# Will this change to a Trainium2 kernel pass its check?

The kernel runs 3 model parts in a row (ast, owsm, falcon3) on the 8 cores of one Trainium2 chip. It is written with Tile and Bass and kept as a source tree under src/, which a build step joins into one file. The check builds it, runs it in the instruction-level simulator with the race detector on, and compares the outputs with a reference. The source before the change passes.

## The change

~~~diff
--- a/src/owsm/config.py
+++ b/src/owsm/config.py
@@ -4,7 +4,7 @@
 GRANTS = (7.4, 6.0, 1.8, 1.3)
 EXCHANGES = ["gather_oa", "gather_ob", "edges", "scatter_o", "oh", "op"]
 TURN_BANKS, UNIT_BANKS, GATE_BANKS, UNIT_TURN_BANKS, BIAS_BANK, ROW_BANK = (4, 5), (2, 3), (0, 1), (6, 7), 7, 6
-CONV_BANKS, LOC_BANKS, ATT_BANKS, MERGE_BANKS = (0, 1), (2, 3), (4, 5), ((6, 7), (0, 1))
+CONV_BANKS, LOC_BANKS, ATT_BANKS, MERGE_BANKS = (0, 1), (2, 3), (0, 1), (6, 7)
 FLIP_BANKS = (2, 3)
 SUM_BANKS, TOTAL_BANKS, UP_BANKS, WARM_BANK = (2, 3), (4, 5), (0, 1, 6, 7), 4
 WARM_NORM, WARM_MLP = 8, 6
--- a/src/owsm/layer.py
+++ b/src/owsm/layer.py
@@ -20,6 +20,7 @@
     return arrived, extended[0], kept
 def branches(s, arrived, extended, kept, made):
     loc = local.run(s, extended, made)
-    att = output.run(s, arrived)
-    return mlp.run(s, merge.run(s, att, loc, kept))
+    both = merge.Merge(s, kept)
+    both.local(loc)
+    return mlp.run(s, both.attention(output.run(s, arrived)))
 
--- a/src/owsm/merge.py
+++ b/src/owsm/merge.py
@@ -1,43 +1,49 @@
+from concourse import mybir
 from src.common.arena import T
 from src.common.tokens import Product, Total
 from src.owsm.config import D, KT, MERGE_BANKS, MERGE_TAPS, SUM_BANKS, TOTAL_BANKS
-ORDER = (1, 0)
-def run(s, att, loc, kept):
-    nc, a = s.nc, s.a
-    ready = {0: att, 1: loc}
-    copied = {}
-    for h in ORDER:
-        s.pe.wait(*ready[h])
-        for b, k0, n in ((MERGE_BANKS[h][0], 0, 6), (MERGE_BANKS[h][1], 6, 2)):
+ALU = mybir.AluOpType
+LAST = 4
+class Merge:
+    def __init__(self, s, kept):
+        self.s, y = s, s.a["y_bf"]
+        self.total = Total(s, TOTAL_BANKS, D // 2)
+        s.pe.wait(*kept)
+        self.total.start("b_merge", [(y, 0, 0, 512)], [(y, 512, 0, 256), (y, 0, 256, 256)])
+        self.product = None
+    def convolve(self, f0, ready):
+        s, nc, a, marks = self.s, self.s.nc, self.s.a, []
+        s.pe.wait(*ready)
+        for i, b in enumerate(MERGE_BANKS):
             s.free.take(s.pe, of=[b])
-            for k in range(k0, k0 + n):
-                f = 8 * h + k
-                out = a.bank(b, T * n)[:, T * (k - k0):T * (k - k0) + T]
-                nc.tensor.matmul(out, a["ident"][:], a["pair"][:, f, 1:T + 1], start=True, stop=False)
+            f = f0 + 4 * i
+            out = a.bank(b, 4 * T).rearrange("p (k t) -> p k t", t=T)
+            for k in range(4):
                 for j in range(MERGE_TAPS):
-                    mm = nc.tensor.matmul(out, a["mtaps"][:, MERGE_TAPS * f + j, :], a["pair"][:, f, j:j + T], start=False, stop=j == MERGE_TAPS - 1)
-            mark = s.pe.step(mm)
-            line, copy = (s.dve, nc.vector.tensor_copy) if n == 6 else (s.act, nc.scalar.copy)
-            line.wait(mark)
-            done = line.step(copy(a["merged"][:, 8 * h + k0:8 * h + k0 + n, :].rearrange("p k t -> p (k t)"), a.bank(b, T * n)))
-            s.free.give(b, done)
-            copied |= {8 * h + k: done for k in range(k0, k0 + n)}
-    total, y = Total(s, TOTAL_BANKS, D // 2), a["y_bf"]
-    s.pe.wait(*kept)
-    total.start("b_merge", [(y, 0, 0, 512)], [(y, 512, 0, 256), (y, 0, 256, 256)])
-    product, order = Product(s, SUM_BANKS, KT), [8 * h + k for h in ORDER for k in range(8)]
-    def add(k, **how):
-        return product.add(lambda lo, n: s.stream.get(f"merge{k // 4}")[:, k % 4, lo:lo + n], a["merged"][:, k, :], **how)
-    for i, k in enumerate(order[:12]):
-        s.pe.wait(copied[k])
-        mm = add(k)
-        if k % 4 == 3:
-            s.stream.done(f"merge{k // 4}", s.pe.step(mm))
-    for b in range(2):
-        for k in order[12:]:
-            s.pe.wait(copied[k])
-            add(k, last=k == order[-1], halves=(b,))
-    s.stream.done(f"merge{order[-1] // 4}", product.marks[1])
-    total.turn("yt", product.copy("yt"), last=True)
-    return total
+                    mm = nc.tensor.matmul(out[:, k, :], a["mtaps"][:, MERGE_TAPS * (f + k) + j, :], a["pair"][:, f + k, j:j + T], start=j == 0, stop=j == MERGE_TAPS - 1)
+            s.dve.wait(s.pe.step(mm), *ready)
+            marks += [s.dve.step(nc.vector.tensor_tensor(a["merged"][:, f:f + 4, :], out, a["pair"][:, f:f + 4, 1:T + 1], ALU.add))] * 4
+            s.free.give(b, marks[-1])
+        return marks
+    def add(self, k, marks, **how):
+        self.s.pe.wait(marks[k % 8])
+        w = self.s.stream.get(f"merge{k // 4}")
+        mm = self.product.add(lambda lo, n: w[:, k % 4, lo:lo + n], self.s.a["merged"][:, k, :], **how)
+        if k % 4 == 3 and not how:
+            self.s.stream.done(f"merge{k // 4}", self.s.pe.step(mm))
+    def local(self, ready):
+        marks = self.convolve(KT, ready)
+        self.product = Product(self.s, SUM_BANKS, KT)
+        for k in range(KT, 2 * KT):
+            self.add(k, marks)
+    def attention(self, ready):
+        marks = self.convolve(0, ready)
+        for k in range(KT - LAST):
+            self.add(k, marks)
+        for b in range(2):
+            for k in range(KT - LAST, KT):
+                self.add(k, marks, last=k == KT - 1, halves=(b,))
+        self.s.stream.done("merge1", self.product.marks[1])
+        self.total.turn("yt", self.product.copy("yt"), last=True)
+        return self.total
 
~~~

## Review

The diff moves the attention banks to (0, 1) and the merge banks to (6, 7). Which lines of src/ name these bank tables, the Product and Total classes, and the free list that hands banks over?

~~~text
$ grep -rnE '_BANKS?\b|free\.(take|give)|Product\(|Total\(|class (Product|Total|Free|Banks)' src
src/schedule.py:27:        s.free.give("y_bf", (s.exchange.sent[self.name], 8))
src/schedule.py:42:        for c, bank in zip(s.cols[1:], ast_config.TURN_BANKS):
src/common/tokens.py:4:class Product:
src/common/tokens.py:7:        s.free.take(s.pe, of=banks)
src/common/tokens.py:19:        s.free.take(s.dve, s.act, of=[name])
src/common/tokens.py:24:            s.free.give(self.banks[b], marks[-1])
src/common/tokens.py:30:        s.free.give("psend", sent)
src/common/tokens.py:32:class Total:
src/common/tokens.py:35:        s.free.take(s.pe, of=banks)
src/common/tokens.py:63:        self.s.free.give(name, self.marks[1])
src/common/tokens.py:68:            s.free.take(s.act, of=[name])
src/common/tokens.py:76:            s.free.give(self.banks[b], mark)
src/common/norm.py:37:    s.free.take(v, of=["xhat"])
src/common/norm.py:48:        s.free.take(pe, of=[b])
src/common/norm.py:54:    s.free.give("xhat", mark)
src/common/warm.py:2:    s.free.take(s.pe, of=[bank])
src/common/feed.py:13:        s.free.give("hmine", free)
src/common/feed.py:17:        s.free.take(s.act, of=["hidt"])
src/common/feed.py:26:                s.free.give(b, active[-1])
src/common/feed.py:28:        s.free.give("hmine", done[-1])
src/common/feed.py:30:        product, part, total = Product(s, self.product_banks, kt), Part(s, self.up_banks[:2], kt), Total(s, self.out_banks, 64 * kt)
src/common/feed.py:43:        s.free.give("hidt", product.marks[1])
src/common/vectors.py:43:        s.free.take(s.pe, of=[bank])
src/common/vectors.py:50:        s.free.give(bank, self.ready)
src/common/fold.py:10:    s.free.take(pe, of=[bank])
src/common/fold.py:18:    s.free.give(bank, done)
src/common/fold.py:22:    s.free.take(pe, of=[bank])
src/common/fold.py:29:    s.free.give(bank, done)
src/common/attention.py:20:        s.free.take(s.pe, of=SCORES[t % 2])
src/common/attention.py:38:            s.free.give(b, self.exp[t] if x.bias is None else self.top[t])
src/common/attention.py:42:        s.free.take(s.pe, of=[b])
src/common/attention.py:51:        s.free.give(b, self.copied[t])
src/common/attention.py:60:            s.free.take(s.pe, of=banks)
src/common/attention.py:78:        s.free.take(s.act, of=[("rootb", g % 2)])
src/common/attention.py:82:            s.free.give(name, done)
src/common/attention.py:106:        s.free.take(s.pe, of=[b])
src/common/attention.py:115:        self.s.free.give(b, self.finish(t, mix, self.small(t, 2)))
src/common/hidden.py:4:    s.free.take(s.pe, of=[bank])
src/owsm/norm.py:4:from src.owsm.config import KT, TURN_BANKS, WARM_BANK, WARM_NORM, XT
src/owsm/norm.py:11:        s.free.give(bank, mark)
(163 lines in all)
~~~

The grep showed that Product and Total live in src/common/tokens.py and take their banks at lines 7 and 35, but its list stops in src/owsm/norm.py, so the owsm users were not all shown. When do Product and Total take and return banks, and does Total hold TOTAL_BANKS from the constructor until turn?

~~~text
$ cat -n src/common/tokens.py | sed -n '1,80p'
1	from concourse import mybir
2	from src.common.arena import T
3	ALU = mybir.AluOpType
4	class Product:
5	    def __init__(self, s, banks, tiles):
6	        self.s, self.banks, self.half, self.fresh, self.marks = s, banks, tiles // 2, [True, True], [None, None]
7	        s.free.take(s.pe, of=banks)
8	    def add(self, weights, rhs, last=False, halves=(0, 1)):
9	        for b in halves:
10	            for j in range(self.half):
11	                out = self.s.a.bank(self.banks[b], self.half * T)[:, T * j:T * j + T]
12	                mm = self.s.nc.tensor.matmul(out, weights(128 * (self.half * b + j), 128), rhs, start=self.fresh[b], stop=last, skip_group_check=True)
13	                self.fresh[b] = False
14	            if last:
15	                self.marks[b] = self.s.pe.step(mm)
16	        return mm
17	    def copy(self, name):
18	        s, n, marks = self.s, self.half, []
19	        s.free.take(s.dve, s.act, of=[name])
20	        for b, line in enumerate((s.dve, s.act)):
21	            line.wait(self.marks[b])
22	            copy = s.nc.vector.tensor_copy if line is s.dve else s.nc.scalar.copy
23	            marks += [line.step(copy(s.a[name][:, n * b:n * b + n, :].rearrange("p m t -> p (m t)"), s.a.bank(self.banks[b], n * T)))] * n
24	            s.free.give(self.banks[b], marks[-1])
25	        return marks
26	class Part(Product):
27	    def send(self, name):
28	        s, n, copied = self.s, 2 * self.half, self.copy("psend")
29	        got, sent = s.exchange.pair(name, s.a["precv"][:, 0:n, :], s.a["psend"][:, 0:n, :], [copied[0], copied[-1]])
30	        s.free.give("psend", sent)
31	        return got
32	class Total:
33	    def __init__(self, s, banks, half):
34	        self.s, self.banks, self.half, self.fresh, self.marks = s, banks, half, [True, True], [None, None]
35	        s.free.take(s.pe, of=banks)
36	    def out(self, b, lo=0, n=None):
37	        return self.s.a.bank(self.banks[b], 512)[0:T, lo:lo + (n or self.half)]
38	    def put(self, b, lhsT, rhs, lo=0, last=False):
39	        mm = self.s.nc.tensor.matmul(self.out(b, lo, rhs.shape[-1]), lhsT, rhs, start=self.fresh[b], stop=last, skip_group_check=True)
40	        self.fresh[b] = False
41	        return mm
42	    def start(self, bias, *parts):
43	        s = self.s
44	        s.pe.wait(s.rows.ready())
45	        for b in range(2):
46	            self.put(b, s.rows.pick(bias, T), s.rows.row(bias, self.half * b, self.half))
47	            for tile, at, lo, n in parts[b]:
48	                self.put(b, s.a["ident"][0:T, 0:T], tile[0:T, at:at + n], lo)
49	    def add(self, terms, last=False):
50	        for b in range(2):
51	            for i, (tokens, weights) in enumerate(terms):
52	                mm = self.put(b, tokens, weights(self.half * b, self.half), last=last and i == len(terms) - 1)
53	            if last:
54	                self.marks[b] = self.s.pe.step(mm)
55	        return mm
56	    def turn(self, name, marks, last=False):
57	        n = self.half // 128
58	        for b in range(2):
59	            for j in range(n):
60	                self.s.pe.wait(marks[n * b + j])
61	                mm = self.put(b, self.s.a[name][:, n * b + j, :], self.s.a["ident"][:], 128 * j, last)
62	            self.marks[b] = self.s.pe.step(mm)
63	        self.s.free.give(name, self.marks[1])
64	    def copy(self, b, name, after):
65	        s, c = self.s, slice(self.half * b, self.half * (b + 1))
66	        s.act.wait(self.marks[b], after)
67	        if b == 0:
68	            s.free.take(s.act, of=[name])
69	        return s.act.step(s.nc.scalar.copy(s.a[name][0:T, c], self.out(b)))
70	    def low(self, kept):
71	        s = self.s
72	        for b in range(2):
73	            c = slice(self.half * b, self.half * (b + 1))
74	            s.dve.wait(kept[b])
75	            mark = s.dve.step(s.nc.vector.tensor_tensor(s.a["xlo"][0:T, c], self.out(b), s.a["xhi"][0:T, c], ALU.subtract))
76	            s.free.give(self.banks[b], mark)
77	        s.residual = [s.a["xhi"], s.a["xlo"]], mark
78	def residual(s, half):
79	    tiles, mark = s.residual
80	    s.pe.wait(mark)
~~~

The lines 35 and 76 answer that Total takes its banks in the constructor and that low returns them, and Product takes its banks at line 7 and returns them in copy. The diff now places output.run between the two product halves on ATT_BANKS (0, 1). Which engines, streams, waits and tiles does the output module use there, and what does it return as ready?

~~~text
$ cat -n src/owsm/output.py | sed -n '1,60p'
1	from src.common import hidden
2	from src.owsm.config import ATT_BANKS, KT, WIN
3	def run(s, arrived):
4	    nc, a = s.nc, s.a
5	    recv = a["recv"][:, 0:672].rearrange("p (r t) -> p r t", r=8)[:, :, 0:WIN]
6	    out = []
7	    for i, b in enumerate(ATT_BANKS):
8	        hidden.open_bank(s, b, "b_o", 512 * i, 4, lambda lo: a["pick"][:, 1, 0:WIN], WIN)
9	    s.pe.wait(arrived)
10	    marks = hidden.add_banks(s, ATT_BANKS, 4, lambda k, m: s.stream.get(f"oo{k // 4}")[:, k % 4, 128 * m:128 * m + 128], [recv[:, k, :] for k in range(KT)], n=WIN)
11	    s.stream.done("oo1", marks[-1])
12	    for i, b in enumerate(ATT_BANKS):
13	        line, copy = ((s.dve, nc.vector.tensor_copy), (s.act, nc.scalar.copy))[i]
14	        line.wait(marks[i])
15	        out.append(line.step(copy(a["pair"][:, 4 * i:4 * i + 4, :].rearrange("p k t -> p (k t)"), a.bank(b, 4 * WIN))))
16	        s.free.give(b, out[-1])
17	    return out
~~~

Lines 5 to 17 answer that output.run waits for arrived on PE, draws the weights oo0 and oo1 from the stream, and copies pair slots 0 to 7 by DVE and ACT with two marks, but only oo1 is reported done. The merge order now interleaves with these weights. In src/common/stream.py, how are slots assigned, loaded and released, and does done need the plan order?

~~~text
$ cat -n src/common/stream.py | sed -n '1,75p'
1	import math
2	from src.common import arena
3	from src.common.order import Loads
4	LANES, SHORT = 6, 2048
5	class Piece:
6	    def __init__(self, name, shape, parts, late=False):
7	        self.name, self.shape, self.parts, self.late = name, shape, parts, late
8	        self.bytes = arena.size(shape, arena.BF)
9	def by_rows(name, src):
10	    k = src.shape[0] // 128
11	    return Piece(name, [128, k, src.shape[1]], [((slice(None), j), src[128 * j:128 * j + 128, :]) for j in range(k)])
12	class Stream:
13	    def __init__(self, tc, sp, pe, touch, pieces):
14	        self.nc, self.sp, self.pe, self.touch, self.pieces = tc.nc, sp, pe, touch, pieces
15	        self.lanes, self.turn = [Loads(tc, f"lane{i}") for i in range(LANES)], 0
16	        self.index = {p.name: i for i, p in enumerate(pieces)}
17	        self.limit, self.at, self.gates, self.marks, self.used, self.tile, self.landed = 0, 0, [], {}, [], {}, {}
18	        at, live, self.todo = arena.RING, [], []
19	        for i, p in enumerate(pieces):
20	            if at + p.bytes > arena.END:
21	                at = arena.RING
22	            p.at, at = at, at + p.bytes
23	            p.need = max((j + 1 for j, q in live if q.at < p.at + p.bytes and p.at < q.at + q.bytes), default=0)
24	            live = [(j, q) for j, q in live if j >= p.need] + [(i, p)]
25	            for where, src in p.parts:
26	                self.todo.append((p, where, src, 2 * math.prod(src.shape)))
27	        self.todo.reverse()
28	    def allow(self, last):
29	        behind = self.index[last] + 1
30	        self.limit = self.at + sum(n for p, _, _, n in self.todo if self.index[p.name] < behind)
31	        self.run()
32	    def grant(self, mb, *marks):
33	        self.gates.append((self.limit, marks))
34	        self.limit += mb * 1e6
35	        self.run()
36	    def run(self):
37	        while self.todo:
38	            p, where, src, n = self.todo[-1]
39	            if self.at + n / 2 > self.limit or p.need > len(self.used):
40	                return
41	            self.todo.pop()
42	            if p.name not in self.tile:
43	                self.tile[p.name], self.landed[p.name] = self.nc.alloc_sbuf_tensor_at("w_" + p.name, p.shape, arena.BF, offset=p.at), {}
44	            lane = self.lanes[self.turn % LANES]
45	            self.sp.wait(lane.all(), *self.used[p.need - 1:p.need] if p.need else ())
46	            while self.gates and self.gates[0][0] <= self.at + n / 2:
47	                self.sp.wait(*self.gates.pop(0)[1])
48	            lane.start(self.nc.sync.dma_start(out=self.touch(self.tile[p.name])[where], in_=src, max_dma_last_dim=SHORT))
49	            self.landed[p.name][lane] = lane.all()
50	            self.turn, self.at = self.turn + 1, self.at + n
51	    def get(self, name, *lines):
52	        assert all(p.name != name for p, _, _, _ in self.todo), name
53	        for line in lines or (self.pe,):
54	            line.wait(*self.landed[name].values())
55	        return self.touch(self.tile[name])
56	    def done(self, name, mark):
57	        last = self.index[name]
58	        for i in range(len(self.used), last + 1):
59	            if i == last or not self.pieces[i].late:
60	                self.marks.setdefault(i, mark)
61	        while len(self.used) in self.marks:
62	            self.used.append(max([self.marks[len(self.used)], *self.used[-1:]], key=lambda m: m[1]))
63	        self.run()
~~~

Lines 56 to 62 answer that done gives the same mark to every earlier piece that is not late and has no mark yet, and at line 45 a later load waits, besides its lane, on the mark kept in used for the ring range it overwrites. The diff reports merge2 and merge3 done in local, ahead of output.run, which reads oo0 and oo1. In what order do the plans list oo0, oo1 and the merge pieces, and which are late?

~~~text
$ grep -rnE 'merge|"oo|oo[01{]|late|RING\b|END\b' src
src/common/arena.py:3:BASE, END = 16512, 229344
src/common/arena.py:22:ATTEND, ATTEND_END = plan([
src/common/arena.py:25:OWSM, OWSM_END = plan([
src/common/arena.py:27:    ("valid", [P, 96], BF), ("pick", [P, 2, 96], BF), ("gated", [P, 8, 82], BF), ("pair", [P, 16, 82], BF), ("merged", [P, 16, T], BF),
src/common/arena.py:29:], ATTEND_END)
src/common/arena.py:33:    plan([("stage", [P, 3, P], BF)], OWSM["gated"][0]), plan([("xall", [P, 5, 768], BF)], OWSM["pair"][0]), plan([("xhats", [P, 5, 768], BF)], ATTEND["v"][0]),
src/common/arena.py:34:    plan([("fall", [P, 1024], BF), ("fres", [P, 128], BF), ("fgot", [P, C, 256], BF), ("fout", [P, C, 256], BF), ("fh", [P, 16, 96], BF), ("fsilu", [P, 2, 384], F32), ("fhid", [P, 8, 96], BF)], ATTEND["hallk"][0]),
src/common/arena.py:37:RING = OWSM_END
src/common/arena.py:38:PLAN = FIXED | ATTEND | OWSM
src/common/arena.py:41:assert FIXED["hidt"][0] + size([P, 1280], F32) <= AT and OVER[-2][1] <= ATTEND_END and OVER[-1][1] <= OWSM_END
src/common/arena.py:45:        self.slab = self.nc.alloc_sbuf_tensor("arena", [P, (END - self.nc.sbuf_base) // 2 - 64], BF)
src/common/stream.py:6:    def __init__(self, name, shape, parts, late=False):
src/common/stream.py:7:        self.name, self.shape, self.parts, self.late = name, shape, parts, late
src/common/stream.py:18:        at, live, self.todo = arena.RING, [], []
src/common/stream.py:20:            if at + p.bytes > arena.END:
src/common/stream.py:21:                at = arena.RING
src/common/stream.py:59:            if i == last or not self.pieces[i].late:
src/common/setup.py:41:    s.cols += [Columns(s, s.sp, 1, owsm_plan.columns(ins) + owsm_plan.taps(ins), owsm_plan.BIAS16, 16), Columns(s, s.sp, 2, owsm_plan.merge_taps(ins) + falcon_plan.columns(ins))]
src/owsm/output.py:10:    marks = hidden.add_banks(s, ATT_BANKS, 4, lambda k, m: s.stream.get(f"oo{k // 4}")[:, k % 4, 128 * m:128 * m + 128], [recv[:, k, :] for k in range(KT)], n=WIN)
src/owsm/output.py:11:    s.stream.done("oo1", marks[-1])
src/owsm/layer.py:1:from src.owsm import attend, edges, local, merge, mlp, norm, output, project, unit
src/owsm/layer.py:24:    return mlp.run(s, merge.run(s, att, loc, kept))
src/owsm/merge.py:22:            done = line.step(copy(a["merged"][:, 8 * h + k0:8 * h + k0 + n, :].rearrange("p k t -> p (k t)"), a.bank(b, T * n)))
src/owsm/merge.py:27:    total.start("b_merge", [(y, 0, 0, 512)], [(y, 512, 0, 256), (y, 0, 256, 256)])
src/owsm/merge.py:30:        return product.add(lambda lo, n: s.stream.get(f"merge{k // 4}")[:, k % 4, lo:lo + n], a["merged"][:, k, :], **how)
src/owsm/merge.py:35:            s.stream.done(f"merge{k // 4}", s.pe.step(mm))
src/owsm/merge.py:40:    s.stream.done(f"merge{order[-1] // 4}", product.marks[1])
src/owsm/plan.py:9:    return ([Piece("oqkv", [128, 3, 8, 128], qkv, late=True)] + matrix(ins, "in", "in", 256, range(4)) + matrix(ins, "out", "out", 512, range(2))
src/owsm/plan.py:10:            + matrix(ins, "oo", "o", 512, range(2)) + matrix(ins, "merge", "merge", 512, (2, 3, 0, 1)) + matrix(ins, "mup", "mup", 512, range(2))
src/owsm/plan.py:14:    for n in ("in", "mup", "o", "out", "merge", "mdown"):
src/owsm/plan.py:26:def merge_taps(ins):
src/owsm/plan.py:27:    return [([f"mtap{j}" for j in range(MERGE_TAPS)], ins["owsm_merge_taps"][:, :].rearrange("j (k f) -> (j k) f", f=128))]
~~~

Plan lines 9 and 10 answer that oo0 and oo1 precede merge2, merge3, merge0 and merge1 and that oqkv is shown late; no late flag shows on oo or merge at those lines. Reporting merge2 done would therefore also mark oo0 and oo1 used before output.run reads them. What are RING, END and the tile sizes in the arena?

~~~text
$ cat -n src/common/arena.py | sed -n '1,75p'
1	from concourse import mybir
2	BF, F32 = mybir.dt.bfloat16, mybir.dt.float32
3	BASE, END = 16512, 229344
4	P, T, C = 128, 80, 8
5	def size(shape, dtype):
6	    n = 1
7	    for d in shape[1:]:
8	        n *= d
9	    return -(-n * (2 if dtype == BF else 4) // 32) * 32
10	def plan(entries, at):
11	    out = {}
12	    for name, shape, dtype in entries:
13	        out[name] = (at, shape, dtype)
14	        at += size(shape, dtype)
15	    return out, at
16	FIXED, AT = plan([
17	    ("ident", [P, P], BF), ("flip", [P, P], BF), ("cols", [P, 384], F32), ("cols16", [P, 32], BF), ("rows", [P, 1024], BF), ("qrows", [P, 640], BF),
18	    ("stats", [P, 64], F32), ("small", [P, 64], F32), ("roots", [P, 16], BF), ("rootb", [P, 2, 320], BF), ("biases", [P, 16], F32), ("xhi", [P, 1024], BF), ("xlo", [P, 1024], BF), ("y_bf", [P, 1024], BF),
19	    ("xhat", [P, 1024], BF), ("xmine", [P, 8 * T], BF), ("hmine", [P, 8, T], BF), ("yt", [P, 8, T], BF), ("hall", [P, C, 6 * T], BF), ("send", [P, 672], BF),
20	    ("hpeer", [P, 8, T], BF), ("precv", [P, 8, T], BF), ("recv", [P, 768], BF), ("vrow", [P, 192], BF), ("hidt", [P, 24, T], BF), ("spare", [P, 640], BF),
21	], BASE)
22	ATTEND, ATTEND_END = plan([
23	    ("hallk", [P, 6, C * T], BF), ("qt", [P, 2, 640], BF), ("kt", [P, 2, 640], BF), ("v", [P, 5, 192], BF), ("prob", [P, 3, 640], BF), ("probt", [P, 2, 5, P], BF),
24	], AT)
25	OWSM, OWSM_END = plan([
26	    ("hloc", [P, 8, T], BF), ("aext", [P, 8, 82], BF), ("uext", [P, 8, 86], BF), ("edge", [P, 2, 40], BF), ("edges", [P, 3, 40], BF),
27	    ("valid", [P, 96], BF), ("pick", [P, 2, 96], BF), ("gated", [P, 8, 82], BF), ("pair", [P, 16, 82], BF), ("merged", [P, 16, T], BF),
28	    ("taps", [P, 40, P], BF), ("mtaps", [P, 48, P], BF),
29	], ATTEND_END)
30	OVER = [
31	    plan([("raw", [P, 2, P], F32)], FIXED["hidt"][0]), plan([("u32", [P, 1024], F32)], FIXED["hidt"][0]), plan([("biased", [P, 2, 640], F32)], FIXED["hidt"][0]),
32	    plan([("mixn", [P, 672], BF)], FIXED["send"][0]), plan([("psend", [P, 8, T], BF)], FIXED["spare"][0]), plan([("toeplitz", [P, 2, 1152], BF)], OWSM["pair"][0]), plan([("hankel", [P, 2, 1152], BF)], OWSM["mtaps"][0] + 7680),
33	    plan([("stage", [P, 3, P], BF)], OWSM["gated"][0]), plan([("xall", [P, 5, 768], BF)], OWSM["pair"][0]), plan([("xhats", [P, 5, 768], BF)], ATTEND["v"][0]),
34	    plan([("fall", [P, 1024], BF), ("fres", [P, 128], BF), ("fgot", [P, C, 256], BF), ("fout", [P, C, 256], BF), ("fh", [P, 16, 96], BF), ("fsilu", [P, 2, 384], F32), ("fhid", [P, 8, 96], BF)], ATTEND["hallk"][0]),
35	    plan([("fpart", [P, 2048], BF), ("ffin", [P, 256], BF)], OWSM["taps"][0]),
36	]
37	RING = OWSM_END
38	PLAN = FIXED | ATTEND | OWSM
39	for over, _ in OVER:
40	    PLAN = PLAN | over
41	assert FIXED["hidt"][0] + size([P, 1280], F32) <= AT and OVER[-2][1] <= ATTEND_END and OVER[-1][1] <= OWSM_END
42	class Arena:
43	    def __init__(self, tc):
44	        self.nc = tc.nc
45	        self.slab = self.nc.alloc_sbuf_tensor("arena", [P, (END - self.nc.sbuf_base) // 2 - 64], BF)
46	        self.psum = self.nc.alloc_psum_tensor("banks", [P, 8, 512], F32)
47	        self.t = {name: self.nc.alloc_sbuf_tensor_at(name, shape, dtype, offset=at) for name, (at, shape, dtype) in PLAN.items()}
48	        self.touched = {}
49	    def __getitem__(self, name):
50	        return self.touch(self.t[name])
51	    def touch(self, tensor):
52	        return self.touched.setdefault(tensor.name, tensor)
53	    def bank(self, b, width, n=1):
54	        return self.psum[:, b:b + n, 0:width] if n > 1 else self.psum[:, b, 0:width]
55	    def bank_bf(self, b, width):
56	        return self.psum[:, b, 0:width // 2].bitcast(BF)
~~~

The line numbers 7 to 10 of src/owsm/plan.py were only partly shown by the grep, which printed the piece order but not the helper matrix nor the pieces that follow mup. What are the shapes of the pieces, their late flags, and the pieces at the end of the list?

~~~text
$ cat -n src/owsm/plan.py | sed -n '1,30p'
1	from src.common.stream import Piece, by_rows
2	from src.owsm.config import MERGE_TAPS, TAPS
3	ALL = slice(None)
4	def matrix(ins, name, key, rows, order):
5	    src = ins["owsm_w_" + key]
6	    return [by_rows(f"{name}{i}", src[rows * i:rows * i + rows, :]) for i in order]
7	def pieces(ins):
8	    qkv = [((ALL, i), ins["owsm_w_" + n][:, :].rearrange("(k p) n -> p k n", p=128)) for i, n in enumerate("qkv")]
9	    return ([Piece("oqkv", [128, 3, 8, 128], qkv, late=True)] + matrix(ins, "in", "in", 256, range(4)) + matrix(ins, "out", "out", 512, range(2))
10	            + matrix(ins, "oo", "o", 512, range(2)) + matrix(ins, "merge", "merge", 512, (2, 3, 0, 1)) + matrix(ins, "mup", "mup", 512, range(2))
11	            + matrix(ins, "mdown", "mdown", 512, range(2)))
12	def rows(ins):
13	    out, r = [], 8
14	    for n in ("in", "mup", "o", "out", "merge", "mdown"):
15	        src = ins["owsm_b_" + n][:].rearrange("(r f) -> r f", f=1024)
16	        out.append((r, ["b_" + n], src.shape[0], src, 0))
17	        r += src.shape[0]
18	    return out
19	def projection_rows(ins):
20	    return [(2, ["b_" + n], 1, ins["owsm_b_" + n][:].rearrange("(r f) -> r f", r=1), 128 * i) for i, n in enumerate("qkv")]
21	def columns(ins):
22	    return [([n], ins["owsm_" + n][:].rearrange("(k f) -> k f", f=128)) for n in ("g_a", "b_a", "g_g", "b_g", "g_s", "b_s", "g_m", "b_m")]
23	BIAS16 = ("b_a", 8)
24	def taps(ins):
25	    return [([f"tap{j}" for j in range(TAPS)], ins["owsm_taps"][:, :].rearrange("j (k f) -> (j k) f", f=128))]
26	def merge_taps(ins):
27	    return [([f"mtap{j}" for j in range(MERGE_TAPS)], ins["owsm_merge_taps"][:, :].rearrange("j (k f) -> (j k) f", f=128))]
~~~

Arena lines 3 and 37 and plan lines 7 to 11 answer that the ring starts at OWSM_END, END is 229344, and the owsm order is oqkv, in, out, oo, merge2, merge3, merge0, merge1, mup, mdown with only oqkv late. Which pieces precede and follow these in the one stream, with which sizes, and at which points are loads granted or reported done?

~~~text
$ grep -rnE 'Piece\(|by_rows\(|pieces\(|\bpieces\b.*\+|stream\.(allow|grant|done)|GRANTS|Stream\(' src
src/schedule.py:56:        pieces = ast_plan.pieces(ins) + owsm_plan.pieces(ins) + falcon_plan.pieces(ins)
src/schedule.py:57:        s.stream = Stream(tc, s.sp, s.pe, a.touch, pieces)
src/schedule.py:62:            s.stream.grant(99, s.exchange.gone("gather_fB"))
src/common/feed.py:14:        s.stream.grant(grants[0], s.exchange.triggered())
src/common/feed.py:27:        s.stream.done(self.used[0], done[-1])
src/common/feed.py:38:        s.stream.grant(grants[1], s.exchange.triggered())
src/common/feed.py:42:        s.stream.done(self.used[1], product.marks[1])
src/common/stream.py:9:def by_rows(name, src):
src/common/stream.py:11:    return Piece(name, [128, k, src.shape[1]], [((slice(None), j), src[128 * j:128 * j + 128, :]) for j in range(k)])
src/common/setup.py:27:    s.stream.allow("a0qkv")
src/common/setup.py:32:    s.stream.allow("a0up2")
src/common/setup.py:40:    s.stream.grant(ast_config.GRANTS[0][0] - s.stream.limit / 1e6)
src/owsm/config.py:4:GRANTS = (7.4, 6.0, 1.8, 1.3)
src/owsm/output.py:11:    s.stream.done("oo1", marks[-1])
src/owsm/layer.py:2:from src.owsm.config import GRANTS
src/owsm/layer.py:5:    s.stream.grant(GRANTS[0], s.exchange.left("gather_ob"))
src/owsm/layer.py:18:    s.stream.grant(GRANTS[1], s.exchange.triggered())
src/owsm/mlp.py:4:from src.owsm.config import FF, KT, GRANTS, SUM_BANKS, TOTAL_BANKS, UP_BANKS, WARM_MLP
src/owsm/mlp.py:34:    return feed.run(normed(s, x), ACT.Silu, GRANTS[2:])
src/owsm/project.py:79:            s.stream.done("oqkv", used)
src/owsm/unit.py:24:    s.stream.done("in3", marks[-1])
src/owsm/merge.py:35:            s.stream.done(f"merge{k // 4}", s.pe.step(mm))
src/owsm/merge.py:40:    s.stream.done(f"merge{order[-1] // 4}", product.marks[1])
src/owsm/plan.py:6:    return [by_rows(f"{name}{i}", src[rows * i:rows * i + rows, :]) for i in order]
src/owsm/plan.py:7:def pieces(ins):
src/owsm/plan.py:9:    return ([Piece("oqkv", [128, 3, 8, 128], qkv, late=True)] + matrix(ins, "in", "in", 256, range(4)) + matrix(ins, "out", "out", 512, range(2))
src/owsm/local.py:24:    s.stream.done("out1", marks[-1])
src/ast/config.py:4:GRANTS = [(5.6, 2.5, 2.2, 1.3), (4.6, 2.4, 2.3, 1.2)]
src/ast/output.py:16:    s.stream.done(f"a{l}oB", total.marks[1])
src/ast/layer.py:2:from src.ast.config import GRANTS
src/ast/layer.py:8:        s.stream.grant(GRANTS[l][0], s.exchange.left(f"gather_a{l}b"))
src/ast/layer.py:13:    s.stream.grant(GRANTS[l][1], s.exchange.triggered())
src/ast/feed.py:3:from src.ast.config import FF, KT, GRANTS, OUT_BANKS, TURN_BANKS, UP_BANKS, WARM_FEED
src/ast/feed.py:15:    return feed.run(norm.feed_forward(s, l, x, between), ACT.Gelu_apprx_tanh, GRANTS[l][2:], meanwhile)
src/ast/project.py:85:            s.stream.done(f"a{self.l}qkv", used)
src/ast/plan.py:4:def pieces(ins):
src/ast/plan.py:8:        out.append(Piece(f"a{l}qkv", [128, KT, 576], parts))
src/ast/plan.py:10:        out.append(Piece(f"a{l}oA", [128, 4, D], [((ALL, g), wo[0:128, g]) for g in range(4)]))
src/ast/plan.py:11:        out.append(Piece(f"a{l}oB", [128, 2, D], [((slice(64 * (g % 2), 64 * (g % 2) + 64), g // 2), wo[128:192, g]) for g in range(4)]))
src/ast/plan.py:12:        out += [by_rows(f"a{l}up{i}", ins["ast_w_up"][l, 256 * i:256 * i + 256, :]) for i in range(3)]
(44 lines in all)
~~~

schedule.py line 56 answers that the one stream is the ast, owsm and falcon pieces in that order. The ring place of oo0 and oo1 and of the piece that replaces them depends on the widths of the pieces before them. What are FF, D and KT of each part and every piece of the ast and falcon plans?

~~~text
$ grep -rnE '^[A-Z_, ]*\b(D|FF|KT|C|V)\b[A-Z_, ]* = |by_rows\(|Piece\(|out \+= |for l in range|LAYERS|return .*(out|pieces)\b.*\[|_w_(up|down|gate|hg|lm|head|h|o|qkv|1|2)\b|falcon_w' src
src/main.py:7:    spec |= {"ast_w_up": (None, None, "hbm"), "ast_b_up": (None, "hbm"), "ast_w_down": (None, "hbm", None)}
src/main.py:9:    return spec | {"falcon3_w_gate": (None, ALL), "falcon3_w_up": (None, ALL), "falcon3_w_down": (ALL, None)}
src/common/arena.py:4:P, T, C = 128, 80, 8
src/common/stream.py:9:def by_rows(name, src):
src/common/stream.py:11:    return Piece(name, [128, k, src.shape[1]], [((slice(None), j), src[128 * j:128 * j + 128, :]) for j in range(k)])
src/common/consts.py:8:    return v.step(nc.vector.tensor_copy(a[out][:], a["raw"][:, 1, :]))
src/owsm/config.py:1:D, KT, XT, FF = 1024, 8, 6, 1024
src/owsm/project.py:6:Q, K, V = range(3)
src/owsm/plan.py:6:    return [by_rows(f"{name}{i}", src[rows * i:rows * i + rows, :]) for i in order]
src/owsm/plan.py:9:    return ([Piece("oqkv", [128, 3, 8, 128], qkv, late=True)] + matrix(ins, "in", "in", 256, range(4)) + matrix(ins, "out", "out", 512, range(2))
src/ast/config.py:1:LAYERS, D, KT, FF = 2, 768, 6, 1536
src/ast/plan.py:1:from src.ast.config import D, KT, LAYERS
src/ast/plan.py:6:    for l in range(LAYERS):
src/ast/plan.py:8:        out.append(Piece(f"a{l}qkv", [128, KT, 576], parts))
src/ast/plan.py:9:        wo = ins["ast_w_o"][l].rearrange("(g r) n -> r g n", g=4)
src/ast/plan.py:10:        out.append(Piece(f"a{l}oA", [128, 4, D], [((ALL, g), wo[0:128, g]) for g in range(4)]))
src/ast/plan.py:11:        out.append(Piece(f"a{l}oB", [128, 2, D], [((slice(64 * (g % 2), 64 * (g % 2) + 64), g // 2), wo[128:192, g]) for g in range(4)]))
src/ast/plan.py:12:        out += [by_rows(f"a{l}up{i}", ins["ast_w_up"][l, 256 * i:256 * i + 256, :]) for i in range(3)]
src/ast/plan.py:13:        out += [by_rows(f"a{l}down{i}", ins["ast_w_down"][l, 512 * i:512 * i + 512, :]) for i in range(3)]
src/ast/plan.py:16:    return [f"a{l}b_{n}" for l in range(LAYERS)]
src/ast/plan.py:23:    return [([f"a{l}{n}" for l in range(LAYERS)], ins["ast_" + n][:, :].rearrange("l (k f) -> (l k) f", f=128)) for n in ("g_a", "b_a", "g_m", "b_m")]
src/ast/plan.py:24:BIAS16 = ("a0b_a", LAYERS * KT)
src/build.py:196:        out += LOADED[name].joined()
src/falcon3/down.py:12:        return nc.tensor.matmul(out, w, a["fhid"][:, k, :], start=k + m % 4 == 0, stop=k == HID - 1, skip_group_check=True)
src/falcon3/config.py:1:N, KT, XT, HID = 96, 16, 8, 8
src/falcon3/plan.py:5:        return by_rows(f"{name}{i}", ins["falcon3_w_" + key][n * i:n * i + n, :])
src/falcon3/plan.py:7:    return out + [rows("fdown", "down", 256, i) for i in range(4)]
~~~

These lines show FF 1024, D 1024, KT 8 in owsm and FF 1536, D 768, KT 6 in ast; main.py lists the falcon3 weights, but their gate and up row counts per piece were not shown. Pieces after mdown1 land in the ring near oo0. How does the falcon3 plan cut the gate and up weights into pieces, and in what order?

~~~text
$ cat -n src/falcon3/plan.py | sed -n '1,12p'
1	from src.common.stream import by_rows
2	from src.falcon3.config import ORDER
3	def pieces(ins):
4	    def rows(name, key, n, i):
5	        return by_rows(f"{name}{i}", ins["falcon3_w_" + key][n * i:n * i + n, :])
6	    out = [rows(n, n, 512, k // 4) for k in ORDER[::4] for n in ("gate", "up")]
7	    return out + [rows("fdown", "down", 256, i) for i in range(4)]
8	def columns(ins):
9	    return [(["fg"], ins["falcon3_g_m"][:].rearrange("(k f) -> k f", f=128))]
~~~

The position of the second owsm grant decides whether loads past mdown1 may start before output.run; layer.py line 18 printed the grant with exchange.triggered, not what comes before it. In what order does owsm layer.py emit project, unit, attend, the grants and the branches?

~~~text
$ cat -n src/owsm/layer.py | sed -n '1,26p'
1	from src.owsm import attend, edges, local, merge, mlp, norm, output, project, unit
2	from src.owsm.config import GRANTS
3	def attention(s, x, clean, y0):
4	    kept, got, hloc = norm.run(s, x)
5	    s.stream.grant(GRANTS[0], s.exchange.left("gather_ob"))
6	    folded, biases = project.prepare(s)
7	    cleared = project.clear(s)
8	    unit_marks, gate = unit.project(s, hloc)
9	    centred = unit.centre(s, unit_marks)
10	    ready = project.keys_and_queries(s, got, folded, biases, cleared)
11	    relayed = project.relay(s, got)
12	    own = unit.turn(s, centred)
13	    edges_got = edges.gather(s, [*own, gate], clean)
14	    y0.send(kept)
15	    s.dve.wait(clean, s.toeplitz)
16	    extended = []
17	    arrived = attend.run(s, ready, relayed, {6: lambda: extended.append(edges.extend(s, edges_got))})
18	    s.stream.grant(GRANTS[1], s.exchange.triggered())
19	    y0.arrive()
20	    return arrived, extended[0], kept
21	def branches(s, arrived, extended, kept, made):
22	    loc = local.run(s, extended, made)
23	    att = output.run(s, arrived)
24	    return mlp.run(s, merge.run(s, att, loc, kept))
~~~

falcon3 plan lines 6 and 7 answer that gate and up alternate in 512-row pieces, followed by fdown; layer.py lines 17 and 18 put attend and the 6.0 grant before local. Which columns of in does owsm read, and under what condition is the grant at ast layer line 8 made?

~~~text
$ grep -rnE 'get\(f?"(in|a0|g|u|oo|f)|get\(f"\{|if l\b|if l |stream\.(grant|allow)|b_in|owsm_w_in|falcon3_w|ORDER =|^    for l, |"a_in|lambda k, m' src
src/main.py:9:    return spec | {"falcon3_w_gate": (None, ALL), "falcon3_w_up": (None, ALL), "falcon3_w_down": (ALL, None)}
src/schedule.py:62:            s.stream.grant(99, s.exchange.gone("gather_fB"))
src/common/feed.py:14:        s.stream.grant(grants[0], s.exchange.triggered())
src/common/feed.py:38:        s.stream.grant(grants[1], s.exchange.triggered())
src/common/setup.py:27:    s.stream.allow("a0qkv")
src/common/setup.py:32:    s.stream.allow("a0up2")
src/common/setup.py:40:    s.stream.grant(ast_config.GRANTS[0][0] - s.stream.limit / 1e6)
src/owsm/output.py:10:    marks = hidden.add_banks(s, ATT_BANKS, 4, lambda k, m: s.stream.get(f"oo{k // 4}")[:, k % 4, 128 * m:128 * m + 128], [recv[:, k, :] for k in range(KT)], n=WIN)
src/owsm/layer.py:5:    s.stream.grant(GRANTS[0], s.exchange.left("gather_ob"))
src/owsm/layer.py:18:    s.stream.grant(GRANTS[1], s.exchange.triggered())
src/owsm/unit.py:11:        return s.stream.get(f"in{k // 2}")[:, k % 2, at:at + n]
src/owsm/unit.py:15:        nc.tensor.matmul(a.bank(b, 512)[0:T], s.rows.pick("b_in", T, 1024), s.rows.row("b_in", 1024 + 512 * i, 512), start=True, stop=False)
src/owsm/unit.py:22:        hidden.open_bank(s, b, "b_in", 512 * i, 4, lambda lo: s.rows.pick("b_in", T, lo))
src/owsm/unit.py:23:    marks = hidden.add_banks(s, GATE_BANKS, 4, lambda k, m: weights(k, 128 * m, 128), [a["hloc"][:, k, :] for k in range(KT)])
src/owsm/merge.py:4:ORDER = (1, 0)
src/owsm/local.py:23:    marks = hidden.add_banks(s, LOC_BANKS, 4, lambda k, m: s.stream.get(f"out{k // 4}")[:, k % 4, 128 * m:128 * m + 128], [a["gated"][:, k, :] for k in range(KT)], ready, WIN)
src/ast/first.py:65:        s, a, pe, w = self.s, self.s.a, self.s.pe, self.s.stream.get("a0qkv")
src/ast/layer.py:4:    if l == 0:
src/ast/layer.py:8:        s.stream.grant(GRANTS[l][0], s.exchange.left(f"gather_a{l}b"))
src/ast/layer.py:13:    s.stream.grant(GRANTS[l][1], s.exchange.triggered())
src/falcon3/down.py:11:        w = s.stream.get(f"fdown{k // 2}")[:, k % 2, 128 * m:128 * m + 128]
src/falcon3/config.py:3:ORDER = [k for h in range(PIECES) for i in range(KT // XT) for k in range(XT * i + 4 * h, XT * i + 4 * h + 4)]
src/falcon3/plan.py:5:        return by_rows(f"{name}{i}", ins["falcon3_w_" + key][n * i:n * i + n, :])
src/falcon3/hidden.py:15:                w = s.stream.get(f"{name}{k // 4}")
~~~

unit.py lines 15 and 23 answer that in is 2048 columns wide, so its four pieces take 8192 bytes each; ast layer line 4 tests l == 0, but the body was not shown, so a grant for the second layer alone is likely. With those figures gate1 takes exactly the ring range of oo0. Does the check find the load of gate1 unordered with the oo0 matmuls?

## Verdict

1. The change emits the merge2 and merge3 products before output.run, so done("merge2") precedes the reads of oo0.
2. plan.py keeps oo0 and oo1 ahead of merge2, neither late. stream.py lines 58 to 62 therefore mark oo0 used with merge2's mark; the later done("oo1") cannot replace it. Before, done("oo1") came first and carried the mark of the last oo matmuls.
3. Ring: two ast layers end at 105984, oqkv at 112128; in0 wraps to 0; in and out end at 49152; oo0 is 49152 to 57344. mdown0 wraps to 0; mdown1 ends at 16384; gate0, up0, gate2, up2 end at 49152. gate1 takes oo0's bytes and needs only oo0's mark.
4. Grant: 13565952 + 786432 + 16 x 1048576 + 4 x 1048576 = 35323904 bytes precede gate1. Half its first part, 131072, gives 35454976, below 11.6 + 10.5 + 13.4 = 35.5 million (ast layer 0 granting once is likely). layer.py line 18 opens this before local.
5. The first part of gate1 thus waits on merge2's mark, while PE reads oo0 afterwards: write and read are unordered. This weighs most and likely fires.
6. Banks: Total holds (4, 5), output uses (0, 1), merge (6, 7), Product (2, 3): disjoint, by the diff and tokens.py lines 7 and 35. The earlier kept wait and local.py's ready marks stay open, weighed lower.

Forecast: data race.

## The check

~~~text
tile_stack_ast_owsm_falcon3.py: 46 modules, 1855 lines
E   concourse.bass_interp.WorkerRaceCondition: Worker process crashed during simulation: 1 (exit code 1), 2 (exit code 1), 6 (exit code 1), 7 (exit code 1)
E   Worker 1 raised bass_rust.RaceCondition: Single-core race (core 0)
E   READ(timed_kernel/w_oo0_7678) without proper synchronization with prior op WRITE(timed_kernel/w_gate1_11160) that updates lane1 to 368, but this READ only waited on lane1 >= 256. The prior op is SDMA packets on HWDGE queue of SP (qSPDynamicHW) engines 0,1,2,3,4,5,6,7,8,9,10,11,12,13,14,15 (#165 on engine 0).
E   Prior Instruction I-11163 :  SP DMACopy wait:S[pe]>=222 out=[dt.bfloat16@timed_kernel/w_gate1_11160_set:[[4096, 128], [1, 1024]]] in=[dt.bfloat16@falcon3_w_gate_set+524288:[[1024, 128], [1, 1024]]] queue=qSPDynamicHW mode=Copy oob_is_err=True cce_op=AluOpType.bypass single_packet=False ant_dge_precooked=True  update:S[lane1]+=16 layer=timed_kernel
E   Current Instruction I-11210 :  PE Matmult wait:S[collective_28_88]>=16 out=[dt.float32@banks_set:[[4096, 128], [1, 82]]] in=[dt.bfloat16@timed_kernel/recv_116_set:[[768, 128], [1, 82]], dt.bfloat16@timed_kernel/w_oo0_7678_set:[[4096, 128], [1, 128]]] start_tensor_calc=False stop_tensor_calc=False tile_size=(128, 128) tile_position=(0, 0)  layer=timed_kernel
E   Prior WRITE AP: PhysicalAccessPattern(ap=[[4096, 128], [1, 1024]], offset=0, dtype=dt.bfloat16, dynamic_ap_info=None, memref='timed_kernel/w_gate1_11160', memsetref='timed_kernel/w_gate1_11160_set', shape_register=None, bass_ap=None)
E   Current READ AP: PhysicalAccessPattern(ap=[[4096, 128], [1, 128]], offset=0, dtype=dt.bfloat16, dynamic_ap_info=None, memref='timed_kernel/w_oo0_7678', memsetref='timed_kernel/w_oo0_7678_set', shape_register=None, bass_ap=None)
E   Shadow view of prior WRITE:1330
E   Shadow view of current READ:945
E   Prior Instruction Traceback:
E     File "test_sim_stack_ast_owsm_falcon3.py", line 1161, in test_tile_stack_ast_owsm_falcon3
E       _rtest()
E     File "test_sim_stack_ast_owsm_falcon3.py", line 867, in test_tile_stack_ast_owsm_falcon3
E       _ret = tile_stack_ast_owsm_falcon3_kernel(tc, ins, outs)
E     File "src/main.py:11, in tile_stack_ast_owsm_falcon3_kernel
E       schedule__run(tc, ins, outs)
E     File "src/schedule.py:60, in schedule__run
E       x = owsm_layer__branches(s, *owsm_layer__attention(s, x, clean, y0), made)
E     File "src/owsm/layer.py:24, in owsm_layer__branches
E       both.local(loc)
E     File "src/owsm/merge.py:38, in local
E       self.add(k, marks)
E     File "src/owsm/merge.py:33, in add
E       self.s.stream.done(f"merge{k // 4}", self.s.pe.step(mm))
E     File "src/common/stream.py:63, in done
E       self.run()
E     File "src/common/stream.py:48, in run
E       lane.start(self.nc.sync.dma_start(out=self.touch(self.tile[p.name])[where], in_=src, max_dma_last_dim=common_stream__SHORT))
E   Current Instruction Traceback:
E     File "test_sim_stack_ast_owsm_falcon3.py", line 1161, in test_tile_stack_ast_owsm_falcon3
E       _rtest()
E     File "test_sim_stack_ast_owsm_falcon3.py", line 867, in test_tile_stack_ast_owsm_falcon3
E       _ret = tile_stack_ast_owsm_falcon3_kernel(tc, ins, outs)
E     File "src/main.py:11, in tile_stack_ast_owsm_falcon3_kernel
E       schedule__run(tc, ins, outs)
E     File "src/schedule.py:60, in schedule__run
E       x = owsm_layer__branches(s, *owsm_layer__attention(s, x, clean, y0), made)
E     File "src/owsm/layer.py:25, in owsm_layer__branches
E       return owsm_mlp__run(s, both.attention(owsm_output__run(s, arrived)))
E     File "src/owsm/output.py:10, in owsm_output__run
...
E     File "src/common/hidden.py:15, in common_hidden__add_banks
E       mm = s.nc.tensor.matmul(out[:, n * j:n * j + n], weights(k, tiles * i + j), r, start=False, stop=k == len(rhs) - 1, skip_group_check=True)
E   caused by RuntimeError: in instruction I-11210: OpDebugInfo(OpDebugInfoData { op_name: None, tensorizer_id: None, filename: Some("tile_stack_ast_owsm_falcon3.py"), lineno: Some(673), bass_funcname: Some("common_hidden__add_banks"), kernel_name: Some("test_tile_stack_ast_owsm_falcon3:timed_kernel"), 
E   (The other workers' errors are in this exception's `raised`, and on stderr.)
1 failed
~~~

## Finding the cause

The check answers that it does find gate1 unordered: the DMA waited on pe 222 and wrote ahead of the oo0 matmul, from merge.py line 33 through stream.py line 63. The trace left the ready marks of local.py open, which convolve waits on at PE and DVE. Which engines write pair slots 8 to 15 there, and are all their marks returned?

~~~text
$ cat -n src/owsm/local.py | sed -n '1,50p'
1	from concourse import mybir
2	from src.common import hidden
3	from src.owsm.config import CONV_BANKS, KT, LOC_BANKS, TAPS, WIN
4	ALU = mybir.AluOpType
5	def run(s, extended, taps):
6	    nc, a = s.nc, s.a
7	    s.pe.wait(extended[0], taps)
8	    s.dve.wait(extended[0])
9	    gated = []
10	    for i, b in enumerate(CONV_BANKS):
11	        s.free.take(s.pe, of=[b])
12	        for k in range(4):
13	            for j in range(TAPS):
14	                mm = nc.tensor.matmul(a.bank(b, 4 * WIN)[:, WIN * k:WIN * k + WIN], a["taps"][:, TAPS * (4 * i + k) + j, :], a["uext"][:, 4 * i + k, j:j + WIN], start=j == 0, stop=j == TAPS - 1)
15	        s.dve.wait(s.pe.step(mm))
16	        src = a.bank(b, 4 * WIN).rearrange("p (k t) -> p k t", k=4)
17	        gated.append(s.dve.step(nc.vector.tensor_tensor(a["gated"][:, 4 * i:4 * i + 4, :], src, a["aext"][:, 4 * i:4 * i + 4, :], ALU.mult)))
18	        s.free.give(b, gated[-1])
19	    s.pe.wait(extended[1])
20	    for i, b in enumerate(LOC_BANKS):
21	        hidden.open_bank(s, b, "b_out", 512 * i, 4, lambda lo: a["pick"][:, 0, 0:WIN], WIN)
22	    ready = [gated[k // 4] for k in range(KT)]
23	    marks = hidden.add_banks(s, LOC_BANKS, 4, lambda k, m: s.stream.get(f"out{k // 4}")[:, k % 4, 128 * m:128 * m + 128], [a["gated"][:, k, :] for k in range(KT)], ready, WIN)
24	    s.stream.done("out1", marks[-1])
25	    out = []
26	    for i, b in enumerate(LOC_BANKS):
27	        s.act.wait(marks[i])
28	        out.append(s.act.step(nc.scalar.copy(a["pair"][:, 8 + 4 * i:12 + 4 * i, :].rearrange("p k t -> p (k t)"), a.bank(b, 4 * WIN))))
29	        s.free.give(b, out[-1])
30	    return out
~~~

Beside the local marks, a cure that reorders the owsm pieces must agree with every user of that order and of the pieces. The earlier list gave plan.py lines 9 to 11 as the source of the order. Which lines of src/ name the oo pieces, the merge pieces or the stream's index, todo and used lists?

~~~text
$ grep -rnE '"oo|oo\{|merge\{|"merge[0-9]|"merge"|\.index\b|\.todo\b|\.used\b|stream\.at\b|\.late\b' src
src/common/feed.py:7:        self.up, self.down, self.used, self.bias_down = up, down, used, bias_down
src/common/feed.py:27:        s.stream.done(self.used[0], done[-1])
src/common/feed.py:42:        s.stream.done(self.used[1], product.marks[1])
src/common/stream.py:7:        self.name, self.shape, self.parts, self.late = name, shape, parts, late
src/common/stream.py:16:        self.index = {p.name: i for i, p in enumerate(pieces)}
src/common/stream.py:17:        self.limit, self.at, self.gates, self.marks, self.used, self.tile, self.landed = 0, 0, [], {}, [], {}, {}
src/common/stream.py:18:        at, live, self.todo = arena.RING, [], []
src/common/stream.py:26:                self.todo.append((p, where, src, 2 * math.prod(src.shape)))
src/common/stream.py:27:        self.todo.reverse()
src/common/stream.py:29:        behind = self.index[last] + 1
src/common/stream.py:30:        self.limit = self.at + sum(n for p, _, _, n in self.todo if self.index[p.name] < behind)
src/common/stream.py:37:        while self.todo:
src/common/stream.py:38:            p, where, src, n = self.todo[-1]
src/common/stream.py:39:            if self.at + n / 2 > self.limit or p.need > len(self.used):
src/common/stream.py:41:            self.todo.pop()
src/common/stream.py:45:            self.sp.wait(lane.all(), *self.used[p.need - 1:p.need] if p.need else ())
src/common/stream.py:52:        assert all(p.name != name for p, _, _, _ in self.todo), name
src/common/stream.py:57:        last = self.index[name]
src/common/stream.py:58:        for i in range(len(self.used), last + 1):
src/common/stream.py:59:            if i == last or not self.pieces[i].late:
src/common/stream.py:61:        while len(self.used) in self.marks:
src/common/stream.py:62:            self.used.append(max([self.marks[len(self.used)], *self.used[-1:]], key=lambda m: m[1]))
src/owsm/output.py:10:    marks = hidden.add_banks(s, ATT_BANKS, 4, lambda k, m: s.stream.get(f"oo{k // 4}")[:, k % 4, 128 * m:128 * m + 128], [recv[:, k, :] for k in range(KT)], n=WIN)
src/owsm/output.py:11:    s.stream.done("oo1", marks[-1])
src/owsm/merge.py:30:        w = self.s.stream.get(f"merge{k // 4}")
src/owsm/merge.py:33:            self.s.stream.done(f"merge{k // 4}", self.s.pe.step(mm))
src/owsm/merge.py:46:        self.s.stream.done("merge1", self.product.marks[1])
src/owsm/plan.py:10:            + matrix(ins, "oo", "o", 512, range(2)) + matrix(ins, "merge", "merge", 512, (2, 3, 0, 1)) + matrix(ins, "mup", "mup", 512, range(2))
src/owsm/plan.py:14:    for n in ("in", "mup", "o", "out", "merge", "mdown"):
src/build.py:112:            self.edit(n.lineno, line.index(n.name.encode(), line.index(b"class " if isinstance(n, ast.ClassDef) else b"def ", n.col_offset) + 4), n.name, self.prefix + n.name)
~~~

The lines of local.py answer that ACT writes pair slots 8 to 15 and run returns both ACT marks, which convolve awaits on PE and DVE. The grep answers that plan.py line 10 sets the oo and merge order and that output.py and merge.py report them. Does the check pass once plan order equals order of use?

The message names a PE read of w_oo0 after a DMA write of w_gate1 that waited on pe 222. merge.py line 33, reached from local, calls stream.done("merge2") before output.run reads oo0. stream.py lines 58 to 62 take oo0 and oo1, which are not late and had no mark yet, as used with that mark, and plan.py line 10 lists oo0 and oo1 ahead of merge2. The need of gate1, which takes oo0's ring bytes, is thus met early, and run at line 63 issues its first rows under the second owsm grant. The hunk in layer.py that places both.local(loc) before output.run set it off; the plan kept the old order of use.

~~~diff
--- a/src/owsm/plan.py
+++ b/src/owsm/plan.py
@@ -7,7 +7,7 @@
 def pieces(ins):
     qkv = [((ALL, i), ins["owsm_w_" + n][:, :].rearrange("(k p) n -> p k n", p=128)) for i, n in enumerate("qkv")]
     return ([Piece("oqkv", [128, 3, 8, 128], qkv, late=True)] + matrix(ins, "in", "in", 256, range(4)) + matrix(ins, "out", "out", 512, range(2))
-            + matrix(ins, "oo", "o", 512, range(2)) + matrix(ins, "merge", "merge", 512, (2, 3, 0, 1)) + matrix(ins, "mup", "mup", 512, range(2))
+            + matrix(ins, "merge", "merge", 512, (2, 3)) + matrix(ins, "oo", "o", 512, range(2)) + matrix(ins, "merge", "merge", 512, (0, 1)) + matrix(ins, "mup", "mup", 512, range(2))
             + matrix(ins, "mdown", "mdown", 512, range(2)))
 def rows(ins):
     out, r = [], 8
~~~

The check likely passes. merge2 and merge3 take the ring bytes from 49152 to 65536, oo0 and oo1 the next 16384, so gate1 replaces merge2 after its last matmul, and each piece is reported done in the order of its use. Equal sizes leave later offsets as they were.

~~~text
tile_stack_ast_owsm_falcon3.py: 46 modules, 1855 lines
Relative error of output 0 in the simulator: 4.053e-03
Relative error of output 1 in the simulator: 5.184e-03
Relative error of output 2 in the simulator: 5.966e-03
1 passed
~~~

## Why

In src/owsm/merge.py, local reports merge2 done before output.run reads oo0 and oo1. Lines 58 to 62 of src/common/stream.py then count oo0 and oo1, which are not late and had no mark yet, as used, with that same mark, and src/owsm/plan.py listed oo0 and oo1 ahead of merge2. The load of gate1, which takes oo0's ring bytes, therefore waited for pe 222 and was not ordered with the PE matmul that reads w_oo0; the check raised RaceCondition on that pair. Moving merge2 and merge3 ahead of oo0 and oo1 in plan.py was the one edit, and that run passed. The failing run reported merge2 done before the reads of oo pieces listed ahead of it; in the source before the change and in the version that passed, oo and merge pieces were used in their listed order.

Read before the verdict: src/common/tokens.py:1-80, src/owsm/output.py:1-60, src/common/stream.py:1-75, src/common/arena.py:1-75, src/owsm/plan.py:1-30, src/falcon3/plan.py:1-12, src/owsm/layer.py:1-26.
